# Will this change to a Trainium2 kernel pass its check?

The kernel runs 3 model parts in a row (loftr, wavlm, wan) on the 8 cores of one Trainium2 chip. It is written with Tile and Bass and kept as a source tree under src/, which a build step joins into one file. The check builds it, runs it in the instruction-level simulator with the race detector on, and compares the outputs with a reference. The source before the change passes.

## The change

~~~diff
--- a/src/common/exchange.py
+++ b/src/common/exchange.py
@@ -1,7 +1,7 @@
 ALL = [list(range(8))]
 GATHER, SCATTER, ROWS = "R p f -> S p R f", "R p S f -> S p R f", "R (S p) f -> S (R p) f"
-def _sends(tc, pairs, **how):
-    with tc.collective(replica_groups=ALL, shared_outs=[dst for dst, _ in pairs], sems=len(pairs)) as cc:
+def _sends(tc, pairs, stream=None, **how):
+    with tc.collective(replica_groups=ALL, shared_outs=[dst for dst, _ in pairs], sems=len(pairs), stream=stream) as cc:
         incs = [cc.remote_dma_broadcast_einops(dst, src, remote_sem=got, **how) for got, (dst, src) in zip(cc.sems, pairs)]
         for got, inc, (dst, _) in zip(cc.sems, incs, pairs):
             cc.wait_inc(got, inc, acquire=[dst])
@@ -13,5 +13,5 @@
     pool = tc.nc.gpsimd
     gate = pool.keepalive_nop([pool.lower_ap(after)])
     with tc.issue_after(gate.ins):
-        gather(tc, (dst, src), pattern=pattern)
+        _sends(tc, [(dst, src)], stream="quiet", repeat=pattern)
 
--- a/src/schedule.py
+++ b/src/schedule.py
@@ -30,77 +30,76 @@
     y0_all = nc.dram_tensor("y0_all", [8, 80, 768], BF16)
     y1_all = nc.dram_tensor("y1_all", [8, 64, 768], BF16)
     loftr.opening(h, s, k, l, ins)
-    with s.block(h, "stream_loftr"):
-        loftr_front.later_loads(s, l, ins, ("o", "mup"))
+    with s.block(h, "stream_loftr", small=s.late):
+        wan_loads.mem_rows(s, n, ins)
+        wan_loads.cross_columns(s, n, ins)
+        wan_loads.bias_rows(s.late, nc.sync, n, ins)
+        loftr_front.later_loads(s, l, ins, ("o",))
     wavlm.zeros(h, k, w)
     exchange.scatter(tc, (l["l_got"][:, :], l["l_send"][:, :]), pattern=exchange.ROWS)
     loftr.inside(h, k, l)
+    wan.mem_columns(h, k, n)
     with h.section("small_wavlm", [s.late]):
         wavlm_loads.small_loads(h, s.late, nc.scalar, k, w, ins)
     loftr.prefix(h, k, l)
     exchange.scatter(tc, (l["l_pab"][:, :], l["l_pre"][:, :]), pattern=exchange.ROWS)
+    wan.cross_project(h, k, n)
     with h.section("small_wan", [s.late]):
         wan_loads.vector_rows(h, s.late, nc.scalar, k["rows2"], ins)
     with s.block(h, "stream_wavlm", gate=l["l_pab"]):
-        loftr_front.later_loads(s, l, ins, ("mdown",))
+        loftr_front.later_loads(s, l, ins, ("mup", "mdown"))
         wavlm_loads.loads(s, w, ins)
         wan_loads.slot_columns(h, s, n, ins)
+    exchange.quiet_gather(
+        tc, n["n_kv2g"][:, :, :, :, :].rearrange("p t a r c -> p (t a) r c"), flat(n["n_kvs2"], "p t a c -> p (t a) c"),
+        "R p j c -> S p j R c", l["l_pab"][:, :])
     loftr.closing(h, k, l)
     wavlm.vector_table(h, k, w)
     wan.cond(h, k, n)
     wavlm.project(h, s, k, w, l["l_y"], l["l_y"][:, :, 0:NA])
     exchange.gather(tc, (flat(w["w_kg"]), flat3(w["w_ks"])), (w["w_vg"][:, :, :], w["w_vs"][:, :]))
     loftr.rows_out(h, k, l)
-    wan.keep_warm(h, k, 14)
+    wan.cross_keys(h, k, n)
+    wan.keep_warm(h, k, 8)
     wavlm.attention(h, s, k, w, l["l_y"], l["l_y"][:, :, 0:NA])
     with s.block(h, "stream_mod", gate=w["w_vg"], small=s.late):
-        wan_loads.mem_rows(s, n, ins)
-        wavlm_loads.ffn_loads(s, w, ins)
         wan_loads.mod_columns(s, n, ins, 0)
         wan_loads.mod_columns(s, n, ins, 1)
+        wavlm_loads.ffn_loads(s, w, ins)
         wan_loads.late_small(h, s.late, nc.sync, n, ins)
     exchange.gather(tc, *((flat(w[f"w_xg{c}"]), flat3(w[f"w_nb{c}"])) for c in range(2)))
-    wan.mem_columns(h, k, n)
     wan.modulation(h, k, n)
     exchange.gather(tc, (n["n_modg"][:, :].rearrange("p (r c) -> p r c", r=8), n["n_msend"][:, :]))
     exchange.quiet_gather(tc, y0_all[:, :, :], l["l_ynat"][:, :], "R p f -> S R p f", w["w_xg1"][:, :, :, :])
     with s.block(h, "stream_cross", gate=w["w_xg1"]):
-        wan_loads.cross_columns(s, n, ins)
-        wan_loads.square(s, n, ins, "cq", range(0, 1))
+        wan_loads.square(s, n, ins, "cq", range(0, 3))
     wavlm.feed_forward(h, k, w)
     exchange.scatter(tc, *((flat(w[f"w_parts{c}"]), flat(w[f"w_part{c}"])) for c in range(2)))
     wan.spread(h, k, n)
     wan.fold(h, n, range(0, 6))
-    wan.cross_project(h, k, n)
+    wan.keep_warm(h, k, 8)
     with s.block(h, "stream_o", gate=w["w_parts1"]):
-        wan_loads.square(s, n, ins, "cq", range(1, 3))
-        wan_loads.square(s, n, ins, "o", range(0, 1))
+        wan_loads.square(s, n, ins, "o", range(0, 3))
     wavlm.finish(h, k, w)
-    exchange.quiet_gather(
-        tc, n["n_kv2g"][:, :, :, :, :].rearrange("p t a r c -> p (t a) r c"), flat(n["n_kvs2"], "p t a c -> p (t a) c"),
-        "R p j c -> S p j R c", w["w_parts1"][:, :, :, :])
     wan.input_norm(h, k, n, w)
     exchange.gather(tc, (flat(n["n_ng"]), flat3(n["n_wn"])))
     wan.rope_tables(h, k, n)
     with s.block(h, "stream_cq", gate=n["n_ng"]):
         wan_loads.square(s, n, ins, "cq", range(3, 4))
-        wan_loads.square(s, n, ins, "o", range(1, 3))
+        wan_loads.square(s, n, ins, "o", range(3, 4))
+        wan_loads.square(s, n, ins, "co", range(0, 1))
     wan.keep_warm(h, k, 8)
     wan.queries_keys(h, k, n)
     exchange.gather(tc, (n["n_sg"][:, :], n["n_srow"][:, :]), pattern="R p f -> S (R p) f")
     wan.values_rope(h, k, n)
     wan.keep_warm(h, k, 6, bank=5)
     with s.block(h, "stream_co", gate=n["n_sg"]):
-        wan_loads.square(s, n, ins, "o", range(3, 4))
-        wan_loads.square(s, n, ins, "co", range(0, 2))
+        wan_loads.square(s, n, ins, "co", range(1, 4))
     wan.self_attention(h, k, n)
     exchange.scatter(tc, (flat(n["n_recv"]), flat(n["n_send"])))
-    wan.cross_keys(h, k, n)
-    wan.keep_warm(h, k, 8)
+    wan.keep_warm(h, k, 10)
     wan.zeros(h, n)
     wavlm.rows_out(h, k, w)
-    with s.block(h, "stream_last", gate=n["n_recv"]):
-        wan_loads.square(s, n, ins, "co", range(2, 4))
     wan.token_stages(h, k, n, w)
     with s.block(h, "stream_ffn"):
         wan_loads.feed_forward(s, n, ins)
--- a/src/wan/loads.py
+++ b/src/wan/loads.py
@@ -42,15 +42,17 @@
 def feed_forward(s, t, ins):
     s.load(t["n_wup"][:, :, :], weight_view(ins["wan_w_up"]), t["n_wup"])
     s.load(t["n_wdown"][:, :, :], ins["wan_w_down"].rearrange("(k p) n -> p k n", p=112), t["n_wdown"])
+def bias_rows(lane, engine, t, ins):
+    for i, name in enumerate(("b_ck", "b_cv")):
+        lane.up(engine.dma_start(out=t["n_bckv"][0:1, i * 192 : i * 192 + 192], in_=ins["wan_" + name].unsqueeze(0)), 16)
+    lane.holds(t["n_bckv"])
 def late_small(h, lane, engine, t, ins):
     for i, name in enumerate(("b_o", "b_cq", "b_co", "b_down")):
         lane.up(engine.dma_start(out=t["n_bias"][:, i, :], in_=ins["wan_" + name].rearrange("(n p) -> n p", p=128)), 16)
-    for i, name in enumerate(("b_ck", "b_cv")):
-        lane.up(engine.dma_start(out=t["n_bckv"][0:1, i * 192 : i * 192 + 192], in_=ins["wan_" + name].unsqueeze(0)), 16)
     half = h.me(engine) % 2
     for i, name in enumerate(("cos", "sin")):
         src = ins["wan_" + name].rearrange("(a p) d -> p a d", p=128)
         lane.up(engine.dma_start(out=t["n_csn"][:, i * 6 : i * 6 + 4, :], in_=src), 16)
         lane.up(engine.dma_start(out=t["n_csn"][:, i * 6 + 4 : i * 6 + 6, :], in_=src[:, bass.ds(half * 2, 2), :]), 16)
-    lane.holds(t["n_bias"], t["n_bckv"], t["n_csn"])
+    lane.holds(t["n_bias"], t["n_csn"])
 
--- a/src/wan/plan.py
+++ b/src/wan/plan.py
@@ -9,16 +9,16 @@
     *((f"n_hg{c}", [128, 8, 3, 64], BF16, "W1", 36864 + 3072 * c) for c in range(4)),
     *((f"n_part{c}", [128, 8, 3, 64], BF16, "W1", 49152 + 3072 * c) for c in range(4)),
     *((f"n_parts{c}", [128, 8, 3, 64], BF16, "W1", 61440 + 3072 * c) for c in range(4)),
-    ("n_raw", [128, 12, 3, 256], BF16, "WM", 0),
+    ("n_raw", [128, 12, 3, 256], BF16, "W1", 0),
     ("n_wckv", [128, 12, 384], BF16, "WM", 18432),
     ("n_wf", [128, 6, 6, 128], BF16, "WF", 0),
-    ("n_mem", [128, 2, 1536], BF16, "W1", 18432),
-    ("n_memT", [128, 12, 256], BF16, "W1", 24576),
-    ("n_junk", [128, 1536], BF16, "W2", 27648),
+    ("n_mem", [128, 2, 1536], BF16, "W2", 36864),
+    ("n_memT", [128, 12, 256], BF16, "W2", 27648),
+    ("n_junk", [128, 1536], BF16, "AC", 0),
     ("n_junk32", [128, 2, 3, 128], F32, "W2", 30720),
-    ("n_kvs2", [128, 2, 2, 192], BF16, "AC", 23744),
-    ("n_kv2g", [128, 2, 2, 8, 192], BF16, "AC", 0),
-    ("n_k2T", [128, 12, 256], BF16, "AC", 12288),
+    ("n_kvs2", [128, 2, 2, 192], BF16, "AC", 31232),
+    ("n_kv2g", [128, 2, 2, 8, 192], BF16, "WM", 0),
+    ("n_k2T", [128, 12, 256], BF16, "WM", 12288),
     ("n_modg", [128, 72], F32, "CK", 15456),
     ("n_mods", [128, 72], F32, "CK", 15744),
     ("n_sc", [128, 12], BF16, "CK", 16032),
@@ -29,20 +29,20 @@
     ("n_gg", [128, 12], F32, "CK", 16224),
     ("n_r2", [128, 2], F32, "CK", 16288),
     ("n_bias", [12, 4, 128], BF16, "CK", 7264),
-    ("n_bckv", [1, 384], BF16, "CK", 8544),
+    ("n_bckv", [1, 384], BF16, "CK", 5152),
     ("n_wn", [128, 6, 64], BF16, "AC", 29888),
     ("n_ng", [128, 8, 6, 64], BF16, "W2", 18432),
     ("n_csn", [128, 12, 64], BF16, "W1", 64512),
     ("n_dup", [128, 12, 128], BF16, "W2", 24576),
     ("n_cs", [128, 2, 768], BF16, "WM", 24576),
-    ("n_kq", [128, 1792], BF16, "WM", 0),
-    ("n_rot", [128, 1792], BF16, "WM", 3584),
-    ("n_sqr", [128, 2, 512], BF16, "WM", 7168),
-    ("n_t1", [128, 2, 512], BF16, "WM", 9216),
+    ("n_kq", [128, 1792], BF16, "AC", 0),
+    ("n_rot", [128, 1792], BF16, "AC", 3584),
+    ("n_sqr", [128, 2, 512], BF16, "AC", 7168),
+    ("n_t1", [128, 2, 512], BF16, "AC", 9216),
     ("n_t2", [128, 2, 512], BF16, "AC", 33472),
-    ("n_rk", [128, 512], F32, "WM", 11264),
-    ("n_p", [128, 3, 512], BF16, "WM", 13312),
-    ("n_v", [128, 4, 256], BF16, "WM", 16384),
+    ("n_rk", [128, 512], F32, "AC", 11264),
+    ("n_p", [128, 3, 512], BF16, "AC", 13312),
+    ("n_v", [128, 4, 256], BF16, "AC", 16384),
     ("n_pT", [128, 4, 768], BF16, "WM", 18432),
     ("n_srow", [1, 1024], BF16, "AC", 25280),
     ("n_sg", [8, 1024], BF16, "AC", 31424),
@@ -56,18 +56,18 @@
     ("n_x2b", [128, 12, 64], BF16, "W2", 39936),
     ("n_x3", [128, 12, 64], F32, "W2", 41472),
     ("n_x3b", [128, 12, 64], BF16, "W2", 44544),
-    ("n_q2p", [128, 6, 4, 64], BF16, "WM", 0),
-    ("n_p2", [128, 6, 256], BF16, "WM", 3072),
-    ("n_pT2", [128, 12, 128], BF16, "WM", 6144),
-    ("n_cmix", [128, 12, 64], BF16, "WM", 9216),
-    ("n_c", [128, 12, 64], F32, "WM", 10752),
-    ("n_sq", [128, 12, 64], BF16, "WM", 13824),
-    ("n_n", [128, 12, 64], BF16, "WM", 15360),
-    *((f"n_h3{c}", [128, 3, 64], BF16, "WM", 16896 + 384 * c) for c in range(4)),
+    ("n_q2p", [128, 6, 4, 64], BF16, "AC", 0),
+    ("n_p2", [128, 6, 256], BF16, "AC", 3072),
+    ("n_pT2", [128, 12, 128], BF16, "AC", 6144),
+    ("n_cmix", [128, 12, 64], BF16, "AC", 9216),
+    ("n_c", [128, 12, 64], F32, "AC", 10752),
+    ("n_sq", [128, 12, 64], BF16, "AC", 13824),
+    ("n_n", [128, 12, 64], BF16, "AC", 15360),
+    *((f"n_h3{c}", [128, 3, 64], BF16, "AC", 16896 + 384 * c) for c in range(4)),
     ("n_rs", [128, 64], F32, "AC", 22528),
     ("n_hid", [112, 5, 512], BF16, "WM", 18432),
-    ("n_y", [128, 12, 64], BF16, "WM", 0),
-    ("n_ynat", [128, 768], BF16, "WM", 3072),
-    ("n_yall", [128, 8, 768], BF16, "AC", 0),
+    ("n_y", [128, 12, 64], BF16, "AC", 0),
+    ("n_ynat", [128, 768], BF16, "AC", 3072),
+    ("n_yall", [128, 8, 768], BF16, "WM", 0),
 ]
 
~~~

## Review

The diff passes stream="quiet" into tc.collective through exchange._sends and moves many tiles in src/wan/plan.py between the pools WM, W1, W2 and AC, or within a pool, as n_bckv in CK. Starting from that hunk of the plan: which pools and offsets do all tiles of src/wan/plan.py take before the change?

~~~text
$ cat -n src/wan/plan.py | sed -n '1,75p'
1	from src.common.arena import BF16, F32
2	ROWS = [
3	    ("n_wmod", [128, 12, 1152], BF16, "W1", 36864),
4	    *((f"n_wo{q}", [128, 3, 1536], BF16, "W1", 9216 * q) for q in range(4)),
5	    *((f"n_wcq{q}", [128, 3, 1536], BF16, "W1", 36864 + 9216 * q) for q in range(4)),
6	    *((f"n_wco{q}", [128, 3, 1536], BF16, "W2", 9216 * q) for q in range(4)),
7	    ("n_wup", [128, 12, 560], BF16, "W1", 0),
8	    ("n_wdown", [112, 5, 1536], BF16, "W1", 13440),
9	    *((f"n_hg{c}", [128, 8, 3, 64], BF16, "W1", 36864 + 3072 * c) for c in range(4)),
10	    *((f"n_part{c}", [128, 8, 3, 64], BF16, "W1", 49152 + 3072 * c) for c in range(4)),
11	    *((f"n_parts{c}", [128, 8, 3, 64], BF16, "W1", 61440 + 3072 * c) for c in range(4)),
12	    ("n_raw", [128, 12, 3, 256], BF16, "WM", 0),
13	    ("n_wckv", [128, 12, 384], BF16, "WM", 18432),
14	    ("n_wf", [128, 6, 6, 128], BF16, "WF", 0),
15	    ("n_mem", [128, 2, 1536], BF16, "W1", 18432),
16	    ("n_memT", [128, 12, 256], BF16, "W1", 24576),
17	    ("n_junk", [128, 1536], BF16, "W2", 27648),
18	    ("n_junk32", [128, 2, 3, 128], F32, "W2", 30720),
19	    ("n_kvs2", [128, 2, 2, 192], BF16, "AC", 23744),
20	    ("n_kv2g", [128, 2, 2, 8, 192], BF16, "AC", 0),
21	    ("n_k2T", [128, 12, 256], BF16, "AC", 12288),
22	    ("n_modg", [128, 72], F32, "CK", 15456),
23	    ("n_mods", [128, 72], F32, "CK", 15744),
24	    ("n_sc", [128, 12], BF16, "CK", 16032),
25	    ("n_mod0", [128, 12], BF16, "CK", 16064),
26	    ("n_bslot", [128, 8], F32, "CK", 16096),
27	    ("n_btmp", [128, 6], F32, "CK", 16320),
28	    ("n_msend", [128, 9], F32, "CK", 16160),
29	    ("n_gg", [128, 12], F32, "CK", 16224),
30	    ("n_r2", [128, 2], F32, "CK", 16288),
31	    ("n_bias", [12, 4, 128], BF16, "CK", 7264),
32	    ("n_bckv", [1, 384], BF16, "CK", 8544),
33	    ("n_wn", [128, 6, 64], BF16, "AC", 29888),
34	    ("n_ng", [128, 8, 6, 64], BF16, "W2", 18432),
35	    ("n_csn", [128, 12, 64], BF16, "W1", 64512),
36	    ("n_dup", [128, 12, 128], BF16, "W2", 24576),
37	    ("n_cs", [128, 2, 768], BF16, "WM", 24576),
38	    ("n_kq", [128, 1792], BF16, "WM", 0),
39	    ("n_rot", [128, 1792], BF16, "WM", 3584),
40	    ("n_sqr", [128, 2, 512], BF16, "WM", 7168),
41	    ("n_t1", [128, 2, 512], BF16, "WM", 9216),
42	    ("n_t2", [128, 2, 512], BF16, "AC", 33472),
43	    ("n_rk", [128, 512], F32, "WM", 11264),
44	    ("n_p", [128, 3, 512], BF16, "WM", 13312),
45	    ("n_v", [128, 4, 256], BF16, "WM", 16384),
46	    ("n_pT", [128, 4, 768], BF16, "WM", 18432),
47	    ("n_srow", [1, 1024], BF16, "AC", 25280),
48	    ("n_sg", [8, 1024], BF16, "AC", 31424),
49	    ("n_neg", [128, 6], F32, "AC", 23296),
50	    ("n_tot", [128, 6], F32, "AC", 23328),
51	    ("n_rq", [128, 6], F32, "AC", 23360),
52	    ("n_send", [128, 8, 2, 64], BF16, "AC", 18432),
53	    ("n_recv", [128, 8, 2, 64], BF16, "AC", 20480),
54	    ("n_mixB", [128, 4, 64], BF16, "AC", 22784),
55	    ("n_x2", [128, 12, 64], F32, "W2", 36864),
56	    ("n_x2b", [128, 12, 64], BF16, "W2", 39936),
57	    ("n_x3", [128, 12, 64], F32, "W2", 41472),
58	    ("n_x3b", [128, 12, 64], BF16, "W2", 44544),
59	    ("n_q2p", [128, 6, 4, 64], BF16, "WM", 0),
60	    ("n_p2", [128, 6, 256], BF16, "WM", 3072),
61	    ("n_pT2", [128, 12, 128], BF16, "WM", 6144),
62	    ("n_cmix", [128, 12, 64], BF16, "WM", 9216),
63	    ("n_c", [128, 12, 64], F32, "WM", 10752),
64	    ("n_sq", [128, 12, 64], BF16, "WM", 13824),
65	    ("n_n", [128, 12, 64], BF16, "WM", 15360),
66	    *((f"n_h3{c}", [128, 3, 64], BF16, "WM", 16896 + 384 * c) for c in range(4)),
67	    ("n_rs", [128, 64], F32, "AC", 22528),
68	    ("n_hid", [112, 5, 512], BF16, "WM", 18432),
69	    ("n_y", [128, 12, 64], BF16, "WM", 0),
70	    ("n_ynat", [128, 768], BF16, "WM", 3072),
71	    ("n_yall", [128, 8, 768], BF16, "AC", 0),
72	]
~~~

The diff gives tiles new places in AC, WM, W1, W2 and CK. Which lines of src/wavlm place a tile in those regions by name and offset?

~~~text
$ grep -rnE '"(AC|WM|W1|W2|CK|WF)"' src/wavlm
src/wavlm/plan.py:3:    ("w_wk", [128, 6, 768], BF16, "W2", 0),
src/wavlm/plan.py:4:    ("w_wv", [128, 6, 768], BF16, "W2", 9216),
src/wavlm/plan.py:5:    ("w_wq", [128, 6, 768], BF16, "W2", 18432),
src/wavlm/plan.py:6:    ("w_wo", [128, 6, 768], BF16, "W2", 27648),
src/wavlm/plan.py:7:    ("w_wup", [128, 6, 384], BF16, "W2", 36864),
src/wavlm/plan.py:8:    ("w_wdown", [128, 3, 768], BF16, "W2", 41472),
src/wavlm/plan.py:9:    ("w_bias", [6, 5, 128], BF16, "CK", 10336),
src/wavlm/plan.py:10:    ("w_bv", [1, 768], BF16, "CK", 11616),
src/wavlm/plan.py:11:    ("w_mixT", [128, 6, 64], BF16, "CK", 13152),
src/wavlm/plan.py:12:    ("w_vs", [64, 768], BF16, "CK", 13920),
src/wavlm/plan.py:13:    ("w_pos", [128, 6, 256], BF16, "WF", 0),
src/wavlm/plan.py:14:    ("w_qbd", [128, 6, 2, 64], BF16, "WF", 3072),
src/wavlm/plan.py:15:    ("w_vn", [128, 2, 768], BF16, "WF", 4608),
src/wavlm/plan.py:16:    ("w_vg", [64, 8, 768], BF16, "AC", 0),
src/wavlm/plan.py:17:    ("w_kg", [128, 8, 6, 64], BF16, "AC", 12288),
src/wavlm/plan.py:18:    ("w_ks", [128, 6, 64], BF16, "AC", 18432),
src/wavlm/plan.py:19:    ("w_neg", [128, 6], F32, "AC", 19200),
src/wavlm/plan.py:20:    ("w_sum", [128, 6], F32, "AC", 19232),
src/wavlm/plan.py:21:    ("w_x1", [128, 6, 64], F32, "AC", 19456),
src/wavlm/plan.py:22:    ("w_x1b", [128, 6, 64], BF16, "AC", 20992),
src/wavlm/plan.py:23:    ("w_rs", [128, 64], F32, "AC", 21760),
src/wavlm/plan.py:24:    ("w_sq", [128, 6, 64], BF16, "AC", 22016),
src/wavlm/plan.py:25:    ("w_p", [128, 6, 256], BF16, "AC", 25280),
src/wavlm/plan.py:26:    ("w_pT", [128, 12, 128], BF16, "AC", 28352),
src/wavlm/plan.py:27:    ("w_c", [128, 6, 64], F32, "AC", 31424),
src/wavlm/plan.py:28:    ("w_n", [128, 6, 64], F32, "AC", 32960),
src/wavlm/plan.py:29:    *((f"w_nb{c}", [128, 3, 64], BF16, "AC", 34496 + 384 * c) for c in range(2)),
src/wavlm/plan.py:30:    ("w_hid", [128, 3, 512], BF16, "AC", 35264),
src/wavlm/plan.py:31:    *((f"w_xg{c}", [128, 8, 3, 64], BF16, "W2", 3072 * c) for c in range(2)),
src/wavlm/plan.py:32:    *((f"w_part{c}", [128, 8, 3, 64], BF16, "W2", 6144 + 3072 * c) for c in range(2)),
src/wavlm/plan.py:33:    *((f"w_parts{c}", [128, 8, 3, 64], BF16, "W2", 12288 + 3072 * c) for c in range(2)),
src/wavlm/plan.py:34:    ("w_x2", [128, 6, 64], F32, "AC", 25280),
src/wavlm/plan.py:35:    ("w_x2b", [128, 6, 64], BF16, "AC", 26816),
src/wavlm/plan.py:36:    ("w_y", [128, 6, 64], BF16, "AC", 27584),
src/wavlm/plan.py:37:    ("w_ynat", [64, 768], BF16, "AC", 28352),
~~~

The plans show that w_vg holds AC 0 to 12288 and that w_wo starts at W2 27648, where the diff puts n_memT. Which lines of src/ use the moved tiles n_junk, n_mem, n_memT, n_raw, n_kvs2, n_kv2g, n_k2T and n_bckv?

~~~text
$ grep -rnE 'n_junk"|n_mem"|n_memT"|n_raw"|n_kvs2"|n_kv2g"|n_k2T"|n_bckv"|n_wckv"|def (place|tile|alloc|load|up|holds|block|section|keep_warm|mem_columns|cross_keys|cross_project)\b' src
src/wan/tokens.py:70:                out, lhsT=t["n_q2p"][:, pair, 2 * hh : 2 * hh + 2, :], rhs=t["n_k2T"][:, 2 * pair + hh, :],
src/wan/tokens.py:83:                v = t["n_kv2g"][:, rt, 1, :, :].rearrange("p r c -> p (r c)")
src/wan/layer.py:19:def keep_warm(h, k, count, bank=7):
src/wan/layer.py:23:def mem_columns(h, k, t):
src/wan/layer.py:24:    with h.section("wan_mem"):
src/wan/layer.py:27:        h.act.holds(t["n_memT"], h.bank[1])
src/wan/layer.py:28:        h.dve.holds(t["n_memT"], h.bank[0], h.bank[2])
src/wan/layer.py:29:def cross_project(h, k, t):
src/wan/layer.py:33:        h.act.holds(t["n_kvs2"], h.bank[4])
src/wan/layer.py:34:        h.dve.holds(t["n_kvs2"], h.bank[3])
src/wan/layer.py:35:def cross_keys(h, k, t):
src/wan/layer.py:38:        h.pe.holds(t["n_kv2g"], k["ident"], *h.bank[0:3])
src/wan/crosskv.py:14:                src = t["n_mem"][:, tt, (b * 4 + i) * 128 : (b * 4 + i) * 128 + 128]
src/wan/crosskv.py:19:        have = lane.up(copy(t["n_memT"][:, b * 4 : b * 4 + 4, :], view.rearrange("p (k r) -> p k r", r=256)))
src/wan/crosskv.py:25:        nc.tensor.matmul(out, lhsT=k["ones"][0:1, :], rhs=t["n_bckv"][0:1, :], start=True, stop=False)
src/wan/crosskv.py:27:            ins = nc.tensor.matmul(out, lhsT=t["n_memT"][:, kk, tt * 128 : tt * 128 + 128], rhs=t["n_wckv"][:, kk, :], start=False, stop=kk == 11)
src/wan/crosskv.py:31:        lane.up(copy(t["n_kvs2"][:, tt, :, :], out.rearrange("p (a c) -> p a c", a=2)))
src/wan/crosskv.py:38:        src = t["n_kv2g"][:, tt, 0, :, :].rearrange("p r c -> p (r c)")
src/wan/crosskv.py:39:        act.then(nc.scalar.activation(t["n_junk"][:, :], src, ACT.Square, accum_out=t["n_r2"][:, tt : tt + 1]))
src/wan/crosskv.py:43:        src = t["n_kv2g"][:, tt, 0, :, :].rearrange("p r c -> p (r c)")
src/wan/crosskv.py:54:                src = t["n_kv2g"][:, tt, 0, :, :].rearrange("p r c -> p (r c)")[:, head * 128 : head * 128 + 128]
src/wan/crosskv.py:61:            out, src, g = t["n_k2T"][:, head, :], view[:, i * 256 : i * 256 + 256], t["n_gg"][:, head : head + 1]
src/wan/plan.py:12:    ("n_raw", [128, 12, 3, 256], BF16, "WM", 0),
src/wan/plan.py:13:    ("n_wckv", [128, 12, 384], BF16, "WM", 18432),
src/wan/plan.py:15:    ("n_mem", [128, 2, 1536], BF16, "W1", 18432),
src/wan/plan.py:16:    ("n_memT", [128, 12, 256], BF16, "W1", 24576),
src/wan/plan.py:17:    ("n_junk", [128, 1536], BF16, "W2", 27648),
src/wan/plan.py:19:    ("n_kvs2", [128, 2, 2, 192], BF16, "AC", 23744),
src/wan/plan.py:20:    ("n_kv2g", [128, 2, 2, 8, 192], BF16, "AC", 0),
src/wan/plan.py:21:    ("n_k2T", [128, 12, 256], BF16, "AC", 12288),
src/wan/plan.py:32:    ("n_bckv", [1, 384], BF16, "CK", 8544),
src/wan/mod.py:36:                bank[:, i : i + 1], lhsT=t["n_raw"][:, kk, i // 2, (i % 2) * 128 : (i % 2) * 128 + 128],
src/wan/mod.py:59:            low = t["n_raw"][:, 6 + kk, :, bass.ds(at[0], 128)]
src/wan/mod.py:60:            top = t["n_raw"][:, kk, :, bass.ds(at[1], 128)]
src/wan/loads.py:8:    def up(dst, src):
src/wan/loads.py:25:    s.halves(("n", "mem"), t["n_mem"], ins["wan_mem"], parts=1)
src/wan/loads.py:28:        s.load(t["n_wckv"][:, :, i * 192 : i * 192 + 192], weight_view(ins["wan_" + name]), t["n_wckv"])
src/wan/loads.py:37:        s.load(t["n_raw"][:, :, i, :], weight_view(ins["wan_" + name])[:, :, bass.ds(first * 128, 256)], t["n_raw"])
src/wan/loads.py:49:        lane.up(engine.dma_start(out=t["n_bckv"][0:1, i * 192 : i * 192 + 192], in_=ins["wan_" + name].unsqueeze(0)), 16)
src/wan/loads.py:55:    lane.holds(t["n_bias"], t["n_bckv"], t["n_csn"])
(51 lines in all)
~~~

The grep put the write of n_junk at src/wan/crosskv.py line 39 and the naming of n_k2T as out at 61. The diff runs cross_keys between the gather of w_vg and wavlm.attention, and n_junk moves to AC 0, inside w_vg. What does crosskv.py read, write and wait for, and what orders the write at line 39?

~~~text
$ cat -n src/wan/crosskv.py | sed -n '1,66p'
1	import math
2	from concourse import mybir
3	from src.common import norms
4	from src.wan.config import D, EPS, G_CK, G_CQ
5	ALU, ACT = mybir.AluOpType, mybir.ActivationFunctionType
6	BF16 = mybir.dt.bfloat16
7	def turn_mem(h, k, t, banks):
8	    nc, pe, act, dve = h.nc, h.pe, h.act, h.dve
9	    for b, bank in enumerate(banks):
10	        view = bank[:, :].bitcast(BF16)
11	        for i in range(4):
12	            for tt in range(2):
13	                at = i * 256 + tt * 128
14	                src = t["n_mem"][:, tt, (b * 4 + i) * 128 : (b * 4 + i) * 128 + 128]
15	                ins = nc.tensor.transpose(view[:, at : at + 128], src, k["ident"][:, :])
16	        turned = pe.up(ins)
17	        lane, copy = (act, nc.scalar.copy) if b % 2 else (dve, nc.vector.tensor_copy)
18	        lane.wait(pe, turned)
19	        have = lane.up(copy(t["n_memT"][:, b * 4 : b * 4 + 4, :], view.rearrange("p (k r) -> p k r", r=256)))
20	        pe.wait(lane, have)
21	def project(h, k, t, banks):
22	    nc, pe, act, dve = h.nc, h.pe, h.act, h.dve
23	    for tt, bank in enumerate(banks):
24	        out = bank[:, 0:384]
25	        nc.tensor.matmul(out, lhsT=k["ones"][0:1, :], rhs=t["n_bckv"][0:1, :], start=True, stop=False)
26	        for kk in range(12):
27	            ins = nc.tensor.matmul(out, lhsT=t["n_memT"][:, kk, tt * 128 : tt * 128 + 128], rhs=t["n_wckv"][:, kk, :], start=False, stop=kk == 11)
28	        done = pe.up(ins)
29	        lane, copy = (act, nc.scalar.copy) if tt else (dve, nc.vector.tensor_copy)
30	        lane.wait(pe, done)
31	        lane.up(copy(t["n_kvs2"][:, tt, :, :], out.rearrange("p (a c) -> p a c", a=2)))
32	def keys(h, k, t, banks):
33	    nc, pe, act, dve = h.nc, h.pe, h.act, h.dve
34	    vecs = k["vecs2"]
35	    dve.up(nc.vector.tensor_tensor(t["n_gg"][:, :], vecs[:, G_CQ : G_CQ + 12], vecs[:, G_CK : G_CK + 12], ALU.mult))
36	    gains = dve.n
37	    for tt in range(2):
38	        src = t["n_kv2g"][:, tt, 0, :, :].rearrange("p r c -> p (r c)")
39	        act.then(nc.scalar.activation(t["n_junk"][:, :], src, ACT.Square, accum_out=t["n_r2"][:, tt : tt + 1]))
40	    scale = norms.rsqrt(h, t["n_r2"][:, :], t["n_r2"][:, :], 1.0 / D, EPS)
41	    dve.wait(act, scale)
42	    for tt in range(2):
43	        src = t["n_kv2g"][:, tt, 0, :, :].rearrange("p r c -> p (r c)")
44	        ins = nc.vector.tensor_scalar(src, src, t["n_r2"][:, tt : tt + 1], None, ALU.mult)
45	    pe.wait(dve, dve.up(ins))
46	    act.wait(dve, gains)
47	    free = {}
48	    for b in range(3):
49	        bank = banks[b]
50	        view = bank[:, :].bitcast(BF16)
51	        for i in range(4):
52	            head = b * 4 + i
53	            for tt in range(2):
54	                src = t["n_kv2g"][:, tt, 0, :, :].rearrange("p r c -> p (r c)")[:, head * 128 : head * 128 + 128]
55	                ins = nc.tensor.transpose(view[:, i * 256 + tt * 128 : i * 256 + tt * 128 + 128], src, k["ident"][:, :])
56	        turned = pe.up(ins)
57	        lane = act if b % 2 else dve
58	        lane.wait(pe, turned)
59	        for i in range(4):
60	            head = b * 4 + i
61	            out, src, g = t["n_k2T"][:, head, :], view[:, i * 256 : i * 256 + 256], t["n_gg"][:, head : head + 1]
62	            if lane is act:
63	                ins = nc.scalar.activation(out, src, ACT.Copy, scale=g)
64	            else:
65	                ins = nc.vector.tensor_scalar(out, src, g, None, ALU.mult)
66	        lane.up(ins)
~~~

crosskv.py lines 37 to 39 read n_kv2g and overwrite all 128 partitions of n_junk with activation; no wait stands in that function before the first of these writes. The acquiring section was pointed to at src/wan/layer.py line 35. Does the section of cross_keys claim n_junk?

~~~text
$ cat -n src/wan/layer.py | sed -n '1,60p'
1	from src.common import ffn
2	from src.common.lanes import GELU, LN_EXP
3	from src.common.warm import warm
4	from src.wan import close, crosskv, mod, qkv, rope, selfatt, tokens
5	from src.wan.config import B_UP, KA, KB, KT, QA, QB, UP_ROWS, UP_TILES
6	def _names(t, *ns):
7	    return [t["n_" + n] for n in ns]
8	def cond(h, k, t):
9	    with h.section("wan_cond"):
10	        mod.silu(h, k, t)
11	        h.table(LN_EXP)
12	        h.act.holds(t["n_mods"], k["vecs2"])
13	        h.dve.holds(*_names(t, "sc", "mods"), k["vecs2"])
14	def modulation(h, k, t):
15	    with h.section("wan_mod"):
16	        mod.columns(h, k, t, h.bank[7])
17	        h.pe.holds(*_names(t, "wmod", "sc"), h.bank[7])
18	        h.dve.holds(t["n_msend"], k["vecs2"], h.bank[7])
19	def keep_warm(h, k, count, bank=7):
20	    with h.section("warm"):
21	        warm(h, k, h.bank[bank], count)
22	        h.pe.holds(k["ident"], h.bank[bank])
23	def mem_columns(h, k, t):
24	    with h.section("wan_mem"):
25	        crosskv.turn_mem(h, k, t, h.bank[0:3])
26	        h.pe.holds(*_names(t, "mem", "memT"), k["ident"], *h.bank[0:3])
27	        h.act.holds(t["n_memT"], h.bank[1])
28	        h.dve.holds(t["n_memT"], h.bank[0], h.bank[2])
29	def cross_project(h, k, t):
30	    with h.section("wan_cross_project"):
31	        crosskv.project(h, k, t, h.bank[3:5])
32	        h.pe.holds(*_names(t, "memT", "wckv", "bckv"), k["ones"], *h.bank[3:5])
33	        h.act.holds(t["n_kvs2"], h.bank[4])
34	        h.dve.holds(t["n_kvs2"], h.bank[3])
35	def cross_keys(h, k, t):
36	    with h.section("wan_keys"):
37	        crosskv.keys(h, k, t, h.bank[0:3])
38	        h.pe.holds(t["n_kv2g"], k["ident"], *h.bank[0:3])
39	        h.act.holds(*_names(t, "kv2g", "junk", "r2", "gg", "k2T"), *h.bank[0:3])
40	        h.dve.holds(*_names(t, "kv2g", "gg", "r2", "k2T"), k["vecs2"], *h.bank[0:3])
41	def spread(h, k, t):
42	    with h.section("wan_spread"):
43	        mod.slot_bias(h, k, t, h.bank[5], mod.spread(h, t))
44	        h.pe.holds(*_names(t, "raw", "mod0"), h.bank[5])
45	        h.dve.holds(*_names(t, "mod0", "modg", "mods", "bslot", "btmp"), k["vecs2"], k["percore"], h.bank[5])
46	def fold(h, t, rows):
47	    with h.section("wan_fold"):
48	        mod.fold(h, t, rows)
49	        h.act.holds(*_names(t, "raw", "mods", "junk32"))
50	        h.dve.holds(*_names(t, "raw", "mods", "wf", "junk32"))
51	def rope_tables(h, k, t):
52	    with h.section("wan_tables"):
53	        rope.tables(h, k, t, h.bank[4:6])
54	        h.pe.holds(t["n_dup"], k["ident"], *h.bank[4:6])
55	        h.act.holds(t["n_cs"], h.bank[5])
56	        h.dve.holds(*_names(t, "csn", "dup", "cs"), h.bank[4])
57	def input_norm(h, k, t, w):
58	    with h.section("wan_input"):
59	        close.input_norm(h, k, t, w, lambda i: None)
60	        h.pe.holds(w["w_y"], w["w_sq"], k["ones"], *h.bank[6:8])
~~~

Line 39 of src/wan/layer.py shows that Act claims n_junk in section wan_keys, so whether the overlap with w_vg is ordered depends on the placement of tiles. The import in the plan points to src/common/arena. How does src/common/arena.py turn a plan row into memory, and how are overlaps treated?

~~~text
$ grep -rnE . src/common/arena.py
1:from concourse import mybir
2:BF16, F32 = mybir.dt.bfloat16, mybir.dt.float32
3:SIZES = dict(W1=73728, W2=46080, WM=27648, WF=9216, CK=16384, AC=38912)
4:def region_starts():
5:    at, out = 0, {}
6:    for name, size in SIZES.items():
7:        out[name] = at
8:        at += size
9:    return out, at
10:STARTS, TOTAL = region_starts()
11:class Arena:
12:    def __init__(self, nc):
13:        self.nc = nc
14:        self.base = -(-nc.sbuf_base // 32) * 32
15:        self.fence = nc.alloc_sbuf_tensor("arena", [128, TOTAL], mybir.dt.uint8, align_bytes=32)
16:        self.placed = {}
17:    def place(self, name, shape, dtype, region, offset=0):
18:        size = mybir.dt.size(dtype)
19:        for n in shape[1:]:
20:            size *= n
21:        assert offset % 32 == 0 and offset + size <= SIZES[region], (name, offset, size, region)
22:        t = self.nc.alloc_sbuf_tensor_at(name, list(shape), dtype, offset=self.base + STARTS[region] + offset)
23:        self.placed[name] = t
24:        return t
25:    def plan(self, rows):
26:        return {name: self.place(name, shape, dtype, region, offset) for name, shape, dtype, region, offset in rows}
~~~

src/common/arena.py lines 17 to 24 place each tensor at a fixed byte offset by alloc_sbuf_tensor_at and refuse no overlap, so n_junk at AC 0 with 3072 bytes covers slots 0 and 1 of w_vg. The diff calls wavlm.attention after cross_keys. Does attend.py still read w_vg?

~~~text
$ cat -n src/wavlm/attend.py | sed -n '1,60p'
1	from concourse import bass, mybir
2	from src.common import attend
3	from src.wavlm.config import N
4	BF16 = mybir.dt.bfloat16
5	def window_attention(h, s, k, t):
6	    nc, pe, act, dve = h.nc, h.pe, h.act, h.dve
7	    first = (h.me(nc.tensor) // 4) * 4
8	    window = h.me(nc.sync) // 4
9	    vg = t["w_vg"][:, :, :].rearrange("p (w a b) f -> p w a b f", w=2, a=2)
10	    for b in range(2):
11	        s.v.up(nc.sync.dma_start(out=t["w_vn"][b * 64 : b * 64 + 64, :, :], in_=vg[:, window, :, b, :]), 16)
12	    s.v.holds(t["w_vn"], t["w_vg"])
13	    def score(pair, out):
14	        nc.tensor.matmul(out, lhsT=k["flip"][:, :], rhs=t["w_pos"][:, pair, :], start=True, stop=False, skip_group_check=True)
15	        return nc.tensor.matmul(
16	            out, lhsT=t["w_qbd"][:, pair, :, :], rhs=t["w_kg"][:, bass.ds(first, 4), pair, :], start=False, stop=True,
17	            skip_group_check=True,
18	        )
19	    done = attend.weights(
20	        h, k, score=score, banks=h.bank[0:3], p=t["w_p"], pT=t["w_pT"], neg=t["w_neg"], total=t["w_sum"], turn_banks=h.bank[3:5],
21	    )
22	    pe.wait(s.v, s.v.n)
23	    for part in range(2):
24	        bank = h.bank[part]
25	        pe.wait(*done[part])
26	        for i in range(3):
27	            pair = part * 3 + i
28	            for rt in range(2):
29	                ins = nc.tensor.matmul(
30	                    bank[:, i * 128 : (i + 1) * 128], lhsT=t["w_vn"][:, rt, pair * 128 : (pair + 1) * 128],
31	                    rhs=t["w_pT"][:, pair * 2 + rt, :], start=rt == 0, stop=rt == 1,
32	                )
33	        mixed = pe.up(ins)
34	        for half, (lane, copy) in enumerate(((act, nc.scalar.copy), (dve, nc.vector.tensor_copy))):
35	            rows = slice(half * 64, half * 64 + 64)
36	            lane.wait(pe, mixed)
37	            src = bank[rows, 0:384].rearrange("p (k n) -> p k n", n=128)[:, :, half * 64 : half * 64 + 64]
38	            lane.up(copy(t["w_mixT"][rows, part * 3 : part * 3 + 3, :], src))
~~~

attend.py lines 9 to 12 copy w_vg slots by window after cross_keys; with window 0 that is slots 0 to 3, which include bytes 0 to 3072. What in the libraries judges a read of bytes last written through a different tensor, and are claims matched by byte overlap?

~~~text
$ grep -rnE 'uninit|stale|another tensor|owner|clobber|overlap|unwritten|never written|poison' lib/concourse
(library or docs, not printed)
~~~

The same claims are made by holds inside h.section and by the stream blocks, whose definitions no printed line has shown yet. Which lines of src/common/lanes.py define section and holds?

~~~text
$ grep -rnE 'def |critical|acquire|fence|overlap' src/common/lanes.py
4:    def __init__(self, tc, engine, name):
6:    def up(self, ins, by=1):
10:    def then(self, ins):
13:    def wait(self, lane, count):
16:    def holds(self, *tensors, at=None):
19:    def __init__(self, tc):
29:    def me(self, engine):
34:    def table(self, name):
37:    def section(self, name, extra=()):
42:        with self.tc.tile_critical(name=name, done=done):
~~~

The grep over lib/concourse named overlap code in tile_rust.pyi but did not show what a foreign read is judged as; src/common/lanes.py lines 16 and 37 to 42 were named for holds and section. How does a section acquire its held tensors, and does that order Act's n_junk after the gather of w_vg and before the attention section?

~~~text
$ cat -n src/common/lanes.py | sed -n '1,60p'
1	from contextlib import contextmanager
2	LN_EXP, GELU = "natural_log_exp_and_others", "gelu_apprx_tanh_and_others"
3	class Lane:
4	    def __init__(self, tc, engine, name):
5	        self.e, self.sem, self.n, self.held = engine, tc.alloc_semaphore(name), 0, []
6	    def up(self, ins, by=1):
7	        ins.then_inc(self.sem, by)
8	        self.n += by
9	        return self.n
10	    def then(self, ins):
11	        self.wait(self, self.up(ins))
12	        return self.n
13	    def wait(self, lane, count):
14	        if count:
15	            self.e.wait_ge(lane.sem, count)
16	    def holds(self, *tensors, at=None):
17	        self.held.append((at, [t[:] for t in tensors]))
18	class Hands:
19	    def __init__(self, tc):
20	        self.tc, self.nc = tc, tc.nc
21	        nc = tc.nc
22	        self.pe, self.act, self.dve, self.pool = (
23	            Lane(tc, e, n) for e, n in ((nc.tensor, "pe"), (nc.scalar, "act"), (nc.vector, "dve"), (nc.gpsimd, "pool"))
24	        )
25	        self.sp = Lane(tc, nc.sync, "sp")
26	        self.lanes = [self.pe, self.act, self.dve, self.pool, self.sp]
27	        self._me = {}
28	        self.bank = [nc.alloc_psum_tensor(f"bank{i}", [128, 512]) for i in range(8)]
29	    def me(self, engine):
30	        key = str(engine.engine)
31	        if key not in self._me:
32	            self._me[key] = engine.partition_id()
33	        return self._me[key]
34	    def table(self, name):
35	        self.nc.scalar.preload_act_table_set(name)
36	    @contextmanager
37	    def section(self, name, extra=()):
38	        done = {}
39	        lanes = [*self.lanes, *extra]
40	        for lane in lanes:
41	            lane.n, lane.held = 0, []
42	        with self.tc.tile_critical(name=name, done=done):
43	            yield
44	            for lane in lanes:
45	                assert lane.n or not lane.held, f"{name}: {lane.sem} holds tensors but never counts"
46	                if lane.n:
47	                    done[(lane.sem, lane.n)] = []
48	                for at, tensors in lane.held:
49	                    done.setdefault((lane.sem, at or lane.n), []).extend(tensors)
~~~

lanes.py lines 42 to 49 wrap a section in tile_critical and hand it done, a map from a semaphore count to held tensors; the entry waits are not shown. Does the documentation say whether tile_critical orders accesses of overlapping raw tensors in program order, and how a foreign read is judged?

~~~text
$ grep -rnE 'tile_critical|alloc_sbuf_tensor_at|shared_outs|another tensor|byte range|uninitiali[sz]ed|overlapping' docs
(library or docs, not printed)
~~~

Line 154 of docs 02-tile.md says that Tile takes two tensors as aliases if alloc_sbuf_tensor_at put them on shared bytes under different names (a handle built by the kernel itself does not count), and that it orders accesses to aliases outside a section's body and at its edges; the judgement of a foreign read was not shown. Do library lines say that the simulator reports a read of bytes last written through another tensor?

~~~text
$ grep -rnE 'overwrote|overwritten by|last writ|last wrote|different tensor|another tensor|other tensor|uninitialized (read|sbuf|memory)|[Rr]ead of (uninit|unwritten|stale)|other allocation|another allocation|detect_(uninit|stale)|reads? (bytes|memory) (that|of)' lib/concourse
(library or docs, not printed)
~~~

lib/concourse/bass_interp_rust.pyi lines 461 and 462 say that by default a read raises if its bytes are unwritten or were last written through another tensor. What does the check report for the changed kernel, in which cross_keys writes n_junk before wavlm.attention reads w_vg?

## Verdict

1. The diff runs cross_keys between the gather into w_vg and wavlm.attention, and moves n_junk from W2 27648 to AC 0.
2. Before, cross_keys ran after the scatter into n_recv, long after the attention, and n_junk lay outside AC.
3. src/wavlm/plan.py line 16 puts w_vg at AC 0, with slots of 768 × 2 = 1536 bytes. n_junk has 1536 × 2 = 3072 bytes, so it covers slots 0 and 1. arena.py lines 17 to 24 refuse no overlap.
4. crosskv.py line 39 writes n_junk on Act. layer.py line 39 claims n_junk, and docs 02-tile.md line 154 orders aliases at section edges. The write therefore likely comes after the gather and before the attention, so it likely is not a race.
5. attend.py lines 9 to 12 then copy four slots of w_vg by window. With window 0, on the cores whose id // 4 is 0, these are slots 0 to 3, two of them overwritten. Nothing refills them.
6. bass_interp_rust.pyi lines 461 and 462 say such a read raises by default; with that check off it would give wrong values. The bad read weighs most.
7. Still open: the "quiet" stream and its counts, the loftr occupants of WM, AC and CK, the new n_mem, n_memT and n_raw places, and the gates of the streams. Any of them could stop the kernel earlier.

Forecast: bad read.

## The check

~~~text
tile_stack_loftr_wavlm_wan.py: 37 modules, 1868 lines
E   concourse.bass_interp.WorkerFailure: Worker process crashed during simulation: 1 (exit code 1), 2 (exit code 1), 3 (exit code 1), 4 (exit code 1)
E   Worker 1 raised RuntimeError: Attempt to read data for sbuf tensor timed_kernel/w_vg_157 (id: 70) accessed memory that's potentially conflicting with
E     - timed_kernel/n_junk_215 (debug: Some(OpDebugInfo(OpDebugInfoData { op_name: None, tensorizer_id: None, filename: Some("tile_stack_loftr_wavlm_wan.py"), lineno: Some(25), bass_funcname: Some("common_arena__Arena.place"), kernel_name: Some("test_tile_stack_loftr_wavlm_wan:timed_kernel"), 
E    [len(self.mem_ids) = 185]
E   caused by RuntimeError: in instruction I-1248: OpDebugInfo(OpDebugInfoData { op_name: None, tensorizer_id: None, filename: Some("tile_stack_loftr_wavlm_wan.py"), lineno: Some(1513), bass_funcname: Some("wavlm_attend__window_attention"), kernel_name: Some("test_tile_stack_loftr_wavlm_wan:timed_kernel"), 
E   (The other workers' errors are in this exception's `raised`, and on stderr.)
1 failed
~~~

## Finding the cause

The check failed as a read of w_vg bytes in window_attention that conflict with n_junk. A new place for the 3072 bytes of n_junk is needed while w_vg is live, and the loftr tiles have not been seen. Which regions and offsets do the tiles of src/loftr/ take?

~~~text
$ grep -rnE '"(AC|WM|W1|W2|CK|WF)"' src/loftr
src/loftr/plan.py:3:    ("l_wk", [128, 6, 768], BF16, "W1", 0),
src/loftr/plan.py:4:    ("l_wv", [128, 6, 768], BF16, "W1", 9216),
src/loftr/plan.py:5:    ("l_wq", [128, 6, 768], BF16, "W1", 18432),
src/loftr/plan.py:6:    ("l_wo", [128, 6, 768], BF16, "W1", 27648),
src/loftr/plan.py:7:    ("l_wup", [128, 6, 1536], BF16, "W1", 36864),
src/loftr/plan.py:8:    ("l_wdown", [128, 12, 768], BF16, "W1", 55296),
src/loftr/plan.py:9:    ("l_bias", [12, 5, 128], BF16, "CK", 7264),
src/loftr/plan.py:10:    ("l_bv", [1, 768], BF16, "CK", 8544),
src/loftr/plan.py:11:    ("l_vrows", [128, 128], BF16, "CK", 10080),
src/loftr/plan.py:12:    ("l_xrow", [80, 768], BF16, "AC", 1856),
src/loftr/plan.py:13:    ("l_xT", [128, 6, 80], BF16, "AC", 3392),
src/loftr/plan.py:14:    ("l_c", [128, 6, 80], F32, "AC", 4352),
src/loftr/plan.py:15:    ("l_sq", [128, 6, 80], BF16, "AC", 6272),
src/loftr/plan.py:16:    ("l_rs", [128, 80], F32, "AC", 7232),
src/loftr/plan.py:17:    ("l_n", [128, 6, 80], BF16, "AC", 7552),
src/loftr/plan.py:18:    ("l_h", [128, 6, 80], BF16, "AC", 8512),
src/loftr/plan.py:19:    ("l_kT", [128, 6, 80], BF16, "AC", 9472),
src/loftr/plan.py:20:    ("l_e1", [128, 480], F32, "AC", 10432),
src/loftr/plan.py:21:    ("l_e2", [128, 480], F32, "AC", 12352),
src/loftr/plan.py:22:    ("l_qbd", [128, 6, 2, 80], BF16, "AC", 14272),
src/loftr/plan.py:23:    ("l_v1", [80, 12, 65], BF16, "AC", 16192),
src/loftr/plan.py:24:    ("l_knat", [80, 768], BF16, "AC", 17760),
src/loftr/plan.py:25:    ("l_send", [128, 780], BF16, "AC", 19296),
src/loftr/plan.py:26:    ("l_got", [128, 780], BF16, "AC", 26496),
src/loftr/plan.py:27:    ("l_pre", [128, 780], BF16, "AC", 28064),
src/loftr/plan.py:28:    ("l_pab", [128, 780], BF16, "AC", 29632),
src/loftr/plan.py:29:    ("l_sm", [80, 12, 80], BF16, "AC", 33344),
src/loftr/plan.py:30:    ("l_x1", [128, 6, 80], F32, "AC", 36864),
src/loftr/plan.py:31:    ("l_mix", [80, 768], BF16, "AC", 10432),
src/loftr/plan.py:32:    ("l_mixT", [128, 6, 80], BF16, "AC", 12352),
src/loftr/plan.py:33:    ("l_x1b", [128, 6, 80], BF16, "AC", 17760),
src/loftr/plan.py:34:    ("l_hid", [128, 12, 80], BF16, "AC", 20864),
src/loftr/plan.py:35:    ("l_y", [128, 6, 80], BF16, "AC", 22784),
src/loftr/plan.py:36:    ("l_ynat", [80, 768], BF16, "AC", 23744),
~~~

src/loftr/plan.py lines 3 to 36 show loftr tiles in W1, CK and AC, with none in WM among the printed rows. The wan plan puts n_wckv at WM 18432, a possible place for n_junk. Which lines of src/ use junk, wckv or WM at all?

~~~text
$ grep -rnE 'junk|wckv|"WM"|"pT"|n_pT"' src
src/wan/layer.py:32:        h.pe.holds(*_names(t, "memT", "wckv", "bckv"), k["ones"], *h.bank[3:5])
src/wan/layer.py:39:        h.act.holds(*_names(t, "kv2g", "junk", "r2", "gg", "k2T"), *h.bank[0:3])
src/wan/layer.py:49:        h.act.holds(*_names(t, "raw", "mods", "junk32"))
src/wan/layer.py:50:        h.dve.holds(*_names(t, "raw", "mods", "wf", "junk32"))
src/wan/layer.py:85:        h.pe.holds(*_names(t, "sg", "rot", "p", "v", "pT"), k["ones"], k["ident"], *h.bank)
src/wan/layer.py:86:        h.act.holds(*_names(t, "rk", "rq", "p", "neg", "tot", "pT", "send", "bslot"), *h.bank)
src/wan/layer.py:87:        h.dve.holds(*_names(t, "rk", "rq", "rot", "p", "neg", "tot", "pT", "send", "bslot"), k["percore"], *h.bank)
src/wan/crosskv.py:27:            ins = nc.tensor.matmul(out, lhsT=t["n_memT"][:, kk, tt * 128 : tt * 128 + 128], rhs=t["n_wckv"][:, kk, :], start=False, stop=kk == 11)
src/wan/crosskv.py:39:        act.then(nc.scalar.activation(t["n_junk"][:, :], src, ACT.Square, accum_out=t["n_r2"][:, tt : tt + 1]))
src/wan/plan.py:13:    ("n_wckv", [128, 12, 384], BF16, "WM", 18432),
src/wan/plan.py:17:    ("n_junk", [128, 1536], BF16, "AC", 0),
src/wan/plan.py:18:    ("n_junk32", [128, 2, 3, 128], F32, "W2", 30720),
src/wan/plan.py:20:    ("n_kv2g", [128, 2, 2, 8, 192], BF16, "WM", 0),
src/wan/plan.py:21:    ("n_k2T", [128, 12, 256], BF16, "WM", 12288),
src/wan/plan.py:37:    ("n_cs", [128, 2, 768], BF16, "WM", 24576),
src/wan/plan.py:46:    ("n_pT", [128, 4, 768], BF16, "WM", 18432),
src/wan/plan.py:68:    ("n_hid", [112, 5, 512], BF16, "WM", 18432),
src/wan/plan.py:71:    ("n_yall", [128, 8, 768], BF16, "WM", 0),
src/wan/mod.py:61:            tmp = t["n_junk32"][:, slot, :, :]
src/wan/loads.py:28:        s.load(t["n_wckv"][:, :, i * 192 : i * 192 + 192], weight_view(ins["wan_" + name]), t["n_wckv"])
src/wan/selfatt.py:56:        moved[u] = (lane, lane.up(copy(t["n_pT"][:, :, u * 128 : u * 128 + 128], view.rearrange("p (r t) -> p r t", r=4))))
src/wan/selfatt.py:70:        ins = nc.tensor.matmul(h.bank[0][:, :], lhsT=t["n_v"][:, rt, 0:128], rhs=t["n_pT"][:, rt, 0:512], start=rt == 0, stop=rt == 3)
src/wan/selfatt.py:81:        ins = nc.tensor.matmul(h.bank[1][:, 0:256], lhsT=t["n_v"][:, rt, 128:256], rhs=t["n_pT"][:, rt, 512:768], start=rt == 0, stop=rt == 3)
src/wavlm/layer.py:30:        h.pe.holds(*_names(t, "kg", "qbd", "pos", "p", "vn", "pT", "mixT", "wo", "bias", "x1b", "sq"), *used)
src/wavlm/layer.py:32:        h.act.holds(*_names(t, "p", "pT", "neg", "sum", "mixT", "x1", "x1b", "c", "sq", "rs", "n"), k["vecs2"], *used)
src/wavlm/layer.py:33:        h.dve.holds(*_names(t, "p", "pT", "neg", "sum", "vn", "mixT", "x1", "c", "rs", "n"), src, k["vecs2"], *used)
~~~

The order of the calls decides who else lies at WM 18432 while n_junk is written, and src/ now holds the changed kernel. Which calls in src/schedule.py stand before and after cross_keys, and is cross_project ahead of it?

~~~text
$ cat -n src/schedule.py | sed -n '20,99p'
20	    nc = tc.nc
21	    arena = Arena(nc)
22	    h = Hands(tc)
23	    s = Stream(tc)
24	    s.small, s.rows, s.late, s.v = (Lane(tc, None, n) for n in ("small", "rows", "late", "v"))
25	    k = arena.plan(consts.ROWS)
26	    l, w, n = arena.plan(loftr_plan.ROWS), arena.plan(wavlm_plan.ROWS), arena.plan(wan_plan.ROWS)
27	    ins = {name: v[:] for name, v in ins.items()}
28	    ins["table"] = nc.inline_tensor(consts.table_data(), name="table_in")[:, :]
29	    ins["percore"] = nc.inline_tensor(consts.per_core_data().reshape(8 * 128, consts.PER_CORE), name="percore_in")[:, :]
30	    y0_all = nc.dram_tensor("y0_all", [8, 80, 768], BF16)
31	    y1_all = nc.dram_tensor("y1_all", [8, 64, 768], BF16)
32	    loftr.opening(h, s, k, l, ins)
33	    with s.block(h, "stream_loftr", small=s.late):
34	        wan_loads.mem_rows(s, n, ins)
35	        wan_loads.cross_columns(s, n, ins)
36	        wan_loads.bias_rows(s.late, nc.sync, n, ins)
37	        loftr_front.later_loads(s, l, ins, ("o",))
38	    wavlm.zeros(h, k, w)
39	    exchange.scatter(tc, (l["l_got"][:, :], l["l_send"][:, :]), pattern=exchange.ROWS)
40	    loftr.inside(h, k, l)
41	    wan.mem_columns(h, k, n)
42	    with h.section("small_wavlm", [s.late]):
43	        wavlm_loads.small_loads(h, s.late, nc.scalar, k, w, ins)
44	    loftr.prefix(h, k, l)
45	    exchange.scatter(tc, (l["l_pab"][:, :], l["l_pre"][:, :]), pattern=exchange.ROWS)
46	    wan.cross_project(h, k, n)
47	    with h.section("small_wan", [s.late]):
48	        wan_loads.vector_rows(h, s.late, nc.scalar, k["rows2"], ins)
49	    with s.block(h, "stream_wavlm", gate=l["l_pab"]):
50	        loftr_front.later_loads(s, l, ins, ("mup", "mdown"))
51	        wavlm_loads.loads(s, w, ins)
52	        wan_loads.slot_columns(h, s, n, ins)
53	    exchange.quiet_gather(
54	        tc, n["n_kv2g"][:, :, :, :, :].rearrange("p t a r c -> p (t a) r c"), flat(n["n_kvs2"], "p t a c -> p (t a) c"),
55	        "R p j c -> S p j R c", l["l_pab"][:, :])
56	    loftr.closing(h, k, l)
57	    wavlm.vector_table(h, k, w)
58	    wan.cond(h, k, n)
59	    wavlm.project(h, s, k, w, l["l_y"], l["l_y"][:, :, 0:NA])
60	    exchange.gather(tc, (flat(w["w_kg"]), flat3(w["w_ks"])), (w["w_vg"][:, :, :], w["w_vs"][:, :]))
61	    loftr.rows_out(h, k, l)
62	    wan.cross_keys(h, k, n)
63	    wan.keep_warm(h, k, 8)
64	    wavlm.attention(h, s, k, w, l["l_y"], l["l_y"][:, :, 0:NA])
65	    with s.block(h, "stream_mod", gate=w["w_vg"], small=s.late):
66	        wan_loads.mod_columns(s, n, ins, 0)
67	        wan_loads.mod_columns(s, n, ins, 1)
68	        wavlm_loads.ffn_loads(s, w, ins)
69	        wan_loads.late_small(h, s.late, nc.sync, n, ins)
70	    exchange.gather(tc, *((flat(w[f"w_xg{c}"]), flat3(w[f"w_nb{c}"])) for c in range(2)))
71	    wan.modulation(h, k, n)
72	    exchange.gather(tc, (n["n_modg"][:, :].rearrange("p (r c) -> p r c", r=8), n["n_msend"][:, :]))
73	    exchange.quiet_gather(tc, y0_all[:, :, :], l["l_ynat"][:, :], "R p f -> S R p f", w["w_xg1"][:, :, :, :])
74	    with s.block(h, "stream_cross", gate=w["w_xg1"]):
75	        wan_loads.square(s, n, ins, "cq", range(0, 3))
76	    wavlm.feed_forward(h, k, w)
77	    exchange.scatter(tc, *((flat(w[f"w_parts{c}"]), flat(w[f"w_part{c}"])) for c in range(2)))
78	    wan.spread(h, k, n)
79	    wan.fold(h, n, range(0, 6))
80	    wan.keep_warm(h, k, 8)
81	    with s.block(h, "stream_o", gate=w["w_parts1"]):
82	        wan_loads.square(s, n, ins, "o", range(0, 3))
83	    wavlm.finish(h, k, w)
84	    wan.input_norm(h, k, n, w)
85	    exchange.gather(tc, (flat(n["n_ng"]), flat3(n["n_wn"])))
86	    wan.rope_tables(h, k, n)
87	    with s.block(h, "stream_cq", gate=n["n_ng"]):
88	        wan_loads.square(s, n, ins, "cq", range(3, 4))
89	        wan_loads.square(s, n, ins, "o", range(3, 4))
90	        wan_loads.square(s, n, ins, "co", range(0, 1))
91	    wan.keep_warm(h, k, 8)
92	    wan.queries_keys(h, k, n)
93	    exchange.gather(tc, (n["n_sg"][:, :], n["n_srow"][:, :]), pattern="R p f -> S (R p) f")
94	    wan.values_rope(h, k, n)
95	    wan.keep_warm(h, k, 6, bank=5)
96	    with s.block(h, "stream_co", gate=n["n_sg"]):
97	        wan_loads.square(s, n, ins, "co", range(1, 4))
98	    wan.self_attention(h, k, n)
99	    exchange.scatter(tc, (flat(n["n_recv"]), flat(n["n_send"])))
~~~

src/schedule.py lines 46, 62 and 64 put cross_project before cross_keys before attention, and the grep shows n_wckv read in crosskv.py line 27 only in project, so WM 18432 is spent by then. The open question is n_bckv at CK 5152: which CK ranges does src/common take?

~~~text
$ grep -rnE '"(AC|WM|W1|W2|CK|WF)"' src/common
src/common/consts.py:9:    ("ident", [128, 128], BF16, "CK", 0),
src/common/consts.py:10:    ("flip", [128, 128], BF16, "CK", 256),
src/common/consts.py:11:    ("swap", [128, 128], BF16, "CK", 512),
src/common/consts.py:12:    ("ones", [128, 128], BF16, "CK", 768),
src/common/consts.py:13:    ("causal", [80, 80], BF16, "CK", 1024),
src/common/consts.py:14:    ("pick80", [12, 12, 80], BF16, "CK", 1184),
src/common/consts.py:15:    ("pick64", [12, 12, 64], BF16, "CK", 3104),
src/common/consts.py:16:    ("earlier", [128, 128], BF16, "CK", 4640),
src/common/consts.py:17:    ("every", [128, 128], BF16, "CK", 4896),
src/common/consts.py:18:    ("percore", [128, PER_CORE], F32, "CK", 6688),
src/common/consts.py:19:    ("cols", [128, 4], BF16, "CK", 16128),
src/common/consts.py:20:    ("vecs", [128, 24], F32, "CK", 6752),
src/common/consts.py:21:    ("vecs2", [128, 104], F32, "CK", 6848),
src/common/consts.py:22:    ("rows2", [128, 128], BF16, "WF", 7680),
src/common/consts.py:23:    ("eye", [128, 128], F32, "AC", 0),
src/common/consts.py:24:    ("table", [128, TABLE - 128], F32, "AC", 20864),
~~~

The grep showed no printed CK row of src/common between every, which ends at 4896 + 256 = 5152, and percore at 6688, so n_bckv at 5152 with 384 × 2 = 768 bytes meets none of those rows. With n_junk moved into the spent bytes of n_wckv, does the check pass?

The message names a read of w_vg in window_attention that meets bytes last written through n_junk. The diff's line in src/wan/plan.py moved n_junk to AC 0, and src/schedule.py line 62 runs cross_keys after the gather of line 60 and before the attention of line 64. w_vg starts at AC 0 with slots of 1536 bytes, and the 3072 bytes that crosskv.py line 39 writes destroy slots 0 and 1. attend.py line 11 then copies slots 0 to 3 on cores 0 to 3, which are workers 1 to 4, the ones that crashed. WM 18432 is spent at that time: n_wckv is read in crosskv.py line 27 by cross_project at schedule line 46, and n_pT, n_cs and n_hid come later.

~~~diff
--- a/src/wan/plan.py
+++ b/src/wan/plan.py
@@ -14,7 +14,7 @@
     ("n_wf", [128, 6, 6, 128], BF16, "WF", 0),
     ("n_mem", [128, 2, 1536], BF16, "W2", 36864),
     ("n_memT", [128, 12, 256], BF16, "W2", 27648),
-    ("n_junk", [128, 1536], BF16, "AC", 0),
+    ("n_junk", [128, 1536], BF16, "WM", 18432),
     ("n_junk32", [128, 2, 3, 128], F32, "W2", 30720),
     ("n_kvs2", [128, 2, 2, 192], BF16, "AC", 31232),
     ("n_kv2g", [128, 2, 2, 8, 192], BF16, "WM", 0),
~~~

The check likely passes: n_junk then covers WM 18432 to 21504, beyond n_k2T, which ends at 12288 + 6144 = 18432, and w_vg keeps its gathered slots. The least certain points are the quiet stream and the other moved tiles, which were not all followed.

~~~text
tile_stack_loftr_wavlm_wan.py: 37 modules, 1868 lines
Relative error of output 0 in the simulator: 3.018e-03
Relative error of output 1 in the simulator: 8.437e-03
Relative error of output 2 in the simulator: 8.072e-03
1 passed
~~~

## Why

In src/wan/plan.py the change placed n_junk at AC 0, where src/wavlm/plan.py starts w_vg; its 3072 bytes cover that tile's first two 1536-byte slots. The changed src/schedule.py runs cross_keys between the gather into w_vg and wavlm.attention, so the Square activation in crosskv.py line 39 overwrote gathered values that attend.py line 11 still had to copy for window 0. The failed run names w_vg, n_junk and window_attention, and the crashed workers 1 to 4 are cores 0 to 3, which have window 0. Moving n_junk alone to WM 18432, where n_wckv was already spent, made the check pass with the new call order kept.

In these runs, scratch output failed where it covered gathered values still to be read, and held where the bytes it covered carried nothing still to be read.

Read before the verdict: src/wan/plan.py:1-75, src/wan/crosskv.py:1-66, src/wan/layer.py:1-60, src/wavlm/attend.py:1-60, src/common/lanes.py:1-60.
